# Will this change to a Trainium2 kernel pass its check?

The kernel runs 3 model parts in a row (dcn, ernie, nllbd) on the 8 cores of one Trainium2 chip. It is written with Tile and Bass and kept as a source tree under src/, which a build step joins into one file. The check builds it, runs it in the instruction-level simulator with the race detector on, and compares the outputs with a reference. The source before the change passes.

## The change

~~~diff
--- a/src/common/exchange.py
+++ b/src/common/exchange.py
@@ -8,11 +8,11 @@
         self.guard = tc.collective(replica_groups=CHIP, sems=sems, shared_outs=shared)
     def __enter__(self):
         self.c = self.guard.__enter__()
-        self.free = list(self.c.sems)
+        self.free, self.open = list(self.c.sems), []
         return self
     def __exit__(self, *args):
         return self.guard.__exit__(*args)
-    def _send(self, slot, plan):
+    def _send(self, slot, plan, done=None):
         for arm in self.tc.SwitchCoreId(POOL, n=NODE):
             moves = plan(arm.logical % 8)
             if not moves:
@@ -20,15 +20,23 @@
             routes = [Route(arm, to) for to, *_ in moves]
             scale = 2 if any(len(engines_in(r.mask)) < ENGINES for r in routes) and len({m[0] for m in moves}) == 1 else 1
             engines = share([r.mask for r in routes], [m[3] // scale for m in moves])
-            self.c.remote_dma_fused([r.transfer(m[1], m[2], e, slot) for r, m, e in zip(routes, moves, engines)])
+            transfers = [r.transfer(m[1], m[2], e, slot) for r, m, e in zip(routes, moves, engines)]
+            self.c.remote_dma_fused(transfers, local_sem=done)
+    def _full(self, plan, landing, late):
+        slot, done = self.free.pop(0), self.free.pop(0)
+        self._send(slot, plan, done)
+        self.c.wait_inc(slot, ENGINES, acquire=landing, expected_ns=late)
+        self.open.append(done)
     def swap(self, pairs, late=3000):
-        slot, each = self.free.pop(0), ENGINES // len(pairs)
-        self._send(slot, lambda rank: [(rank ^ 1, dst, src, each) for dst, src in pairs])
-        self.c.wait_inc(slot, each * len(pairs), acquire=[d for d, _ in pairs], expected_ns=late)
+        each = ENGINES // len(pairs)
+        plan = lambda rank: [(rank ^ 1, dst, src, each) for dst, src in pairs]
+        self._full(plan, [d for d, _ in pairs], late)
     def gather_half(self, dst, src, late=3000):
-        slot = self.free.pop(0)
-        self._send(slot, lambda rank: [(2 * p + rank % 2, dst(rank // 2), src, 4) for p in range(4)])
-        self.c.wait_inc(slot, 16, acquire=[dst(p) for p in range(4)], expected_ns=late)
+        plan = lambda rank: [(2 * p + rank % 2, dst(rank // 2), src, 4) for p in range(4)]
+        self._full(plan, [dst(p) for p in range(4)], late)
+    def finish(self):
+        for done in self.open:
+            self.c.wait_inc(done, ENGINES, block_collective=True)
     def scatter(self, plan, count, landing, late=3500):
         slot = self.free.pop(0)
         self._send(slot, plan)
--- a/src/dcn/deep.py
+++ b/src/dcn/deep.py
@@ -14,22 +14,29 @@
     k.stream.release(f"dcn.d1.{i}")
     at = slice(i * c.KT, (i + 1) * c.KT)
     k.exchange.swap([(k["dcn.h1p"][:, at], out[:, at])])
-def second(k, i, bank):
+def second(k, i, bank, between=None):
     out = k["dcn.h2o"] if i else k.new("dcn.h2o")
     n = c.KT // 2
     w, peer = k.stream.get("dcn.d2"), k["dcn.h1p"]
     acc = Accumulators(k, [bank], c.ROWS, n)
-    parts = [(w, 0, k["dcn.h1o"], 8), (w, 8, peer, 4), (w, 12, peer[:, 4:], 4)]
-    project(k, acc, range(n), parts, column=i * n)
+    for m in range(n):
+        parts = [(w, 0, k["dcn.h1o"], 8), (w, 8, peer, 4), (w, 12, peer[:, 4:], 4)]
+        project(k, acc, [m], parts, column=i * n)
+        if between and m == 0:
+            between()
     _relu(k, acc, out, i * n, n, "d2")
     if i:
         k.stream.release("dcn.d2")
     at = slice(i * n, (i + 1) * n)
     k.exchange.swap([(k["dcn.h2p"][:, at], out[:, at])])
-def third(k, banks):
-    w, peer = k.stream.get("dcn.d3"), k["dcn.h2p"]
-    acc = Accumulators(k, banks, 512, c.KT, used=c.ROWS)
-    project(k, acc, range(c.KT), [(w, 0, k["dcn.h2o"], 4), (w, 4, peer, 2), (w, 6, peer[:, 2:], 2)])
-    k.stream.release("dcn.d3")
-    return acc
+class Third:
+    def __init__(self, k, banks):
+        self.k, self.acc = k, Accumulators(k, banks, 512, c.KT, used=c.ROWS)
+    def own(self):
+        w = self.k.stream.get("dcn.d3")
+        project(self.k, self.acc, range(c.KT), [(w, 0, self.k["dcn.h2o"], 4)], last=False)
+    def peer(self):
+        w, peer = self.k.stream.get("dcn.d3"), self.k["dcn.h2p"]
+        project(self.k, self.acc, range(c.KT), [(w, 4, peer, 2), (w, 6, peer[:, 2:], 2)], first=False)
+        self.k.stream.release("dcn.d3")
 
--- a/src/dcn/norm.py
+++ b/src/dcn/norm.py
@@ -19,20 +19,23 @@
     k.exchange.swap([(k["dcn.stat.p"][:], stat[:])])
 def finish(k):
     nc, v = k.nc, k.dcn_vec
-    own, peer, w = k["dcn.stat.o"], k["dcn.stat.p"], k.new("dcn.small")
-    shift, var, rstd, add = (w[:, i, :] for i in range(4))
+    own, peer, w, ab = k["dcn.stat.o"], k["dcn.stat.p"], k.new("dcn.small"), k.new("dcn.ab")
+    shift, var, rstd = (w[:, i, :] for i in range(3))
     nc.vector.tensor_tensor(shift, own[:, 0, :], peer[:, 0, :], op=ALU.subtract)
     nc.vector.tensor_tensor(var, own[:, 1, :], peer[:, 1, :], op=ALU.add)
-    nc.vector.tensor_scalar(shift, shift, 0.5, None, op0=ALU.mult)
-    nc.vector.tensor_tensor(add, shift, shift, op=ALU.mult)
-    nc.vector.scalar_tensor_tensor(var, var, 0.5, add, op0=ALU.mult, op1=ALU.add)
-    norms.rstd(k, rstd, var, c.EPS)
-    nc.vector.tensor_tensor(add, shift, rstd, op=ALU.mult)
-    t = k.new("dcn.work")
-    nc.vector.tensor_tensor(t[:], k["dcn.cen"][:], _over_blocks(rstd), op=ALU.mult)
-    nc.vector.tensor_tensor(t[:], t[:], _over_blocks(add), op=ALU.add)
-    for m in range(c.KT):
-        nc.vector.tensor_scalar(t[:, m, :], t[:, m, :], v.col("g", m), v.col("d3", m), op0=ALU.mult, op1=ALU.add)
+    nc.vector.scalar_tensor_tensor(rstd, shift, 0.5, shift, op0=ALU.mult, op1=ALU.mult)
+    nc.vector.tensor_tensor(var, var, rstd, op=ALU.add)
+    norms.rstd(k, rstd, var, c.EPS, scale=0.5)
+    nc.scalar.copy(ab[:, 0, :], rstd)
+    nc.vector.scalar_tensor_tensor(ab[:, 1, :], shift, 0.5, rstd, op0=ALU.mult, op1=ALU.mult)
+    t, out = k.new("dcn.t"), k.new("dcn.work")
+    half = c.KT // 2
+    for h in range(2):
+        blocks = slice(h * half, (h + 1) * half)
+        for op, i in ((ALU.mult, 0), (ALU.add, 1)):
+            nc.vector.tensor_tensor(t[:, blocks], (t if i else k["dcn.cen"])[:, blocks], norms.over(ab[:, i, :], half), op=op)
+        for m in range(h * half, (h + 1) * half):
+            nc.scalar.activation(out[:, m, :], t[:, m, :], ACT.Identity, scale=v.col("g", m), bias=v.col("d3", m))
 def output(k, acc):
     out, t = k.new("dcn.yo"), k["dcn.work"]
     for m in range(c.KT):
--- a/src/dcn/plan.py
+++ b/src/dcn/plan.py
@@ -11,22 +11,24 @@
     ("dcn.vec.cols", (128, 36), F32, "dcn.load", "dcn.d3"),
     ("dcn.x0o", BLOCK, BF16, "dcn.load", "dcn.d2"),
     ("dcn.x0p", BLOCK, BF16, "dcn.load", "dcn.d2"),
-    ("dcn.x1o", BLOCK, BF16, "dcn.c0", "dcn.c1"),
+    ("dcn.x1o", BLOCK, BF16, "dcn.c0", "dcn.d2"),
     ("dcn.x1p", BLOCK, BF16, "dcn.load", "dcn.c1"),
     ("dcn.x2o", BLOCK, BF16, "dcn.c1", "dcn.d2"),
     ("dcn.x2p", BLOCK, BF16, "dcn.load", "dcn.d2"),
     ("dcn.x3o", BLOCK, BF16, "dcn.d2", "dcn.d2"),
-    ("dcn.h1o", (128, 2 * c.KT, c.ROWS), BF16, "dcn.d1", "dcn.d2"),
+    ("dcn.h1o", (128, 2 * c.KT, c.ROWS), BF16, "dcn.d1", "dcn.d3"),
     ("dcn.h1p", (128, 2 * c.KT, c.ROWS), BF16, "dcn.load", "dcn.d2"),
-    ("dcn.h2o", BLOCK, BF16, "dcn.d2", "dcn.d3"),
+    ("dcn.h2o", BLOCK, BF16, "dcn.d2", "ernie.qkv"),
     ("dcn.h2p", BLOCK, BF16, "dcn.load", "dcn.d3"),
     ("dcn.tmp", (128, 2, c.ROWS), BF16, "dcn.load", "dcn.d2"),
     ("dcn.cen", BLOCK, BF16, "dcn.d2", "dcn.d3"),
     ("dcn.sq", BLOCK, BF16, "dcn.d2", "dcn.d2"),
-    ("dcn.stat.o", (128, 2, c.ROWS), F32, "dcn.d2", "dcn.d3"),
+    ("dcn.stat.o", (128, 2, c.ROWS), F32, "dcn.d2", "ernie.qkv"),
     ("dcn.stat.p", (128, 2, c.ROWS), F32, "dcn.load", "dcn.d3"),
-    ("dcn.work", (128, 4, c.ROWS), F32, "dcn.d3", "dcn.d3"),
-    ("dcn.small", (128, 4, c.ROWS), F32, "dcn.d3", "dcn.d3"),
+    ("dcn.work", BLOCK, F32, "dcn.d3", "dcn.d3"),
+    ("dcn.t", BLOCK, BF16, "dcn.d3", "dcn.d3"),
+    ("dcn.ab", (128, 2, c.ROWS), BF16, "dcn.d3", "dcn.d3"),
+    ("dcn.small", (128, 3, c.ROWS), F32, "dcn.d3", "dcn.d3"),
     ("dcn.yo", BLOCK, BF16, "dcn.d3", "late.mlp"),
     ("dcn.yp", (128, c.KT, 2 * c.NEXT), BF16, "dcn.load", "ernie.qkv"),
     ("dcn.out0", (c.LEAD, c.HALF), BF16, "early.mlp", "early.mlp"),
@@ -42,5 +44,5 @@
     def d1(i):
         return Load(f"dcn.d1.{i}", shape, rows_own_first(core, w["d1"], c.HALF, slice(i * c.HALF, (i + 1) * c.HALF)))
     d2 = Load("dcn.d2", (4 * c.KT, c.HALF), rows_own_first(core, w["d2"], 2 * c.HALF, full), slots=2)
-    return [square("c0"), d1(0), d1(1), square("c1"), d2, square("c2"), square("d3")]
+    return [square("c0"), d1(0), square("c1"), d1(1), square("c2"), d2, square("d3")]
 
--- a/src/ernie/attention.py
+++ b/src/ernie/attention.py
@@ -15,15 +15,17 @@
         self.k, self.part = k, part
         self.banks = scores, turned, mixed
         self.p, self.pt, self.mo = (k.new(f"{part.name}.{n}") for n in ("p", "pt", "mo"))
-    def run(self):
+    def steps(self):
         pending = None
         for turn, s in enumerate(self.part.units):
             ps = self.scores(s, turn)
             if pending:
                 self.mix(*pending)
+                yield
             pending = (s, turn, self.weights(s, turn, ps))
         self.mix(*pending)
         self.k.exchange.swap([(self.k[f"{self.part.name}.mp"][:], self.mo[:])])
+        yield
     def scores(self, s, turn):
         k, nc, tiles = self.k, self.k.nc, s // 2 + 1
         keys = k["ernie.kvall"][:, :, 0, :].rearrange("p j (t n) -> p t j n", n=c.KEYS)
--- a/src/ernie/mlp.py
+++ b/src/ernie/mlp.py
@@ -34,15 +34,18 @@
     head = [Group(k, part, s, b) for s, b in zip(starts, pairs)]
     for g in head:
         g.project(0)
+        yield
     ready()
     for g in head:
         g.project(1)
         g.finish()
+        yield
     for i, s in enumerate(starts[len(head) :]):
         g = Group(k, part, s, pairs[i % len(pairs)])
         g.project(0)
         g.project(1)
         g.finish()
+        yield
 def down(k, part, banks):
     nc, name = k.nc, part.name
     w, hid = [k.stream.get(f"ernie.down.{i}") for i in range(3)], k[name + ".hid"]
@@ -58,5 +61,6 @@
                 nc.scalar.copy(send[:, m, :], acc(m))
         if not own:
             k.exchange.swap([(k[name + ".pp"][:], send[:])])
+        yield
     nc.vector.tensor_tensor(out[:], x[:], k[name + ".pp"][:], op=ALU.add)
 
--- a/src/ernie/plan.py
+++ b/src/ernie/plan.py
@@ -19,7 +19,7 @@
     ("ernie.sq", BOTH, BF16, QKV, QKV),
     ("ernie.r", (128, c.TOK), F32, QKV, QKV),
     ("ernie.gx", BOTH, BF16, QKV, QKV),
-    ("ernie.kv", (128, 2, c.TOK), BF16, QKV, QKV),
+    ("ernie.kv", (128, 2, c.TOK), BF16, QKV, "early.attn"),
     ("ernie.qs", (128, 2, 2, c.TOK), BF16, QKV, QKV),
     ("ernie.rope", (128, 2, 2, 2, c.TOK), BF16, QKV, QKV),
     ("ernie.kvall", (128, 4, 2, c.TOK), BF16, "dcn.load", ATTN),
--- a/src/nllbd/layer.py
+++ b/src/nllbd/layer.py
@@ -1,18 +1,21 @@
 from src.nllbd import attention, inputs, mlp, proj
 from src.nllbd import config as c
-def run(k, banks):
+def run(k, banks, fill):
     attention.buffers(k)
     x0, x1, x2, out = k["nllbd.take"], k.new("nllbd.x1"), k.new("nllbd.x2"), k.new("nllbd.out")
     inputs.norm(k, x0, "a", banks[2:4])
     attention.own(k, banks)
-    proj.output(k, 0, proj.small(k, "o"), k["nllbd.m0"], "b_o", x0, x1, banks[0])
+    fill()
+    proj.output(k, 0, proj.small(k, "o"), k["nllbd.m0"], "b_o", x0, x1, banks[0], fill)
     inputs.norm(k, x1, "c", banks[2:4])
     attention.cross(k, banks)
-    proj.output(k, 1, proj.small(k, "co"), k["nllbd.m1"], "b_co", x1, x2, banks[0])
+    fill()
+    proj.output(k, 1, proj.small(k, "co"), k["nllbd.m1"], "b_co", x1, x2, banks[0], fill)
     k.stream.release("nllbd.small")
     inputs.norm(k, x2, "m", banks[2:4])
     hidden = mlp.up(k, banks[0])
-    proj.output(k, 2, k.stream.get("nllbd.down"), hidden, "b_down", x2, out, banks[1])
+    fill()
+    proj.output(k, 2, k.stream.get("nllbd.down"), hidden, "b_down", x2, out, banks[1], fill)
     k.stream.release("nllbd.down")
     rows = k.outs[2].rearrange("(i j) f -> j i f", j=2)
     for j in range(2):
--- a/src/nllbd/proj.py
+++ b/src/nllbd/proj.py
@@ -22,10 +22,11 @@
             stop = t == tiles - 1 and i == blocks - 1
             nc.tensor.matmul(ps[:, t, :], lhsT=x[:, i, t * n : (t + 1) * n], rhs=w[:, i, :], start=False, stop=stop)
     nc.scalar.copy(out, ps[:])
-def output(k, step, w, x, bias, old, new, bank):
+def output(k, step, w, x, bias, old, new, bank, fill):
     y, landed = k["nllbd.y"][:, step, :], k[f"nllbd.y{step}"]
     rows(k, w, x, 1, bias, y.rearrange("p (t n) -> p t n", t=1), bank)
     k.exchange.gather_all(landed[:], y)
+    fill()
     landed = landed[:].rearrange("p r n -> p (r n)")
     for cols in (slice(0, 512), slice(512, 1024)):
         k.nc.vector.tensor_tensor(new[:, cols], old[:, cols], landed[:, cols], op=ALU.add)
--- a/src/schedule.py
+++ b/src/schedule.py
@@ -62,59 +62,75 @@
             load.fetch(k, x, me, [nc.sync, nc.scalar])
             k.stream.head(loads(ins, me)[:HEAD])
         consts.build(k)
-        k.exchange = stack.enter_context(Exchange(tc, sems=32, shared=shared))
+        k.exchange = stack.enter_context(Exchange(tc, sems=48, shared=shared))
         nc.scalar.preload_act_table_set(norms.TABLES)
         load.vectors(k, nc.scalar)
         stages(k, Core(nc.sync))
 def stages(k, sync):
-    nc, early, late = k.nc, ernie_config.EARLY, ernie_config.LATE
+    with k.tc.manual_schedule(engines={ET.PE, ET.Activation, ET.DVE, ET.Pool}):
+        first_layer(k, sync)
+        early, late = ernie_config.EARLY, ernie_config.LATE
+        qkv.own(k)
+        qkv.peer(k)
+        attention.values(k, 0)
+        memory.fetch(k, k.nc.sync)
+        front(k, early)
+        rest = late_steps(k, late)
+        k.nllbd_vec.turn(5)
+        nllbd_tables.mask(k)
+        memory.run(k, [6, 7])
+        done0 = dcn_out.send(k, [6, 7])
+        done1 = ernie_out.send(k, early)
+        steps = iter(FILL)
+        layer.run(k, [4, 5, 6, 7], lambda: [next(rest, None) for _ in range(next(steps))])
+        for _ in rest:
+            pass
+        store(k, 0, [(*done0, k.y0[:, :])], k.y0[:, :])
+        store(k, 1, [(*done1, k.y1[:, :]), (*k.done2, k.y1[:, :])], k.y1[:, :])
+        k.exchange.finish()
+def first_layer(k, sync):
+    nc = k.nc
     load.turn(k)
+    nllbd_tables.fetch(k, nc.scalar)
+    ernie_tables.fetch(k, Core(nc.scalar), nc.scalar)
     k.dcn_vec.turn(6)
     k.dcn_vec.add("d3", "n", dcn_config.KT)
-    ernie_tables.fetch(k, Core(nc.scalar), nc.scalar)
     k.tmp = k.new("dcn.tmp")
     cross.layer(k, 0, [0, 1])
     deep.first(k, 0, [2, 3])
     k.stream.follow(loads(k.ins, sync)[HEAD:])
+    cross.layer(k, 1, [0, 1])
     deep.first(k, 1, [4, 5])
-    cross.layer(k, 1, [0, 1])
-    deep.second(k, 0, 2)
     cross.layer(k, 2, [0, 1])
-    norm.center(k, 6)
-    deep.second(k, 1, 3)
-    norm.variance(k, 7)
+    deep.second(k, 0, 2, lambda: norm.center(k, 6))
+    deep.second(k, 1, 3, lambda: norm.variance(k, 7))
+    ernie_tables.build(k, 6)
+    last = deep.Third(k, [0, 1, 4, 5])
+    last.own()
     norm.finish(k)
-    ernie_tables.build(k, 7)
-    norm.output(k, deep.third(k, [0, 1, 4, 5]))
-    qkv.own(k)
-    qkv.peer(k)
-    attention.values(k, 0)
-    nllbd_tables.fetch(k, nc.sync)
-    memory.fetch(k, nc.sync)
-    front(k, early)
-    done0 = dcn_out.send(k, [6, 7])
-    done1 = ernie_out.send(k, early)
-    k.nllbd_vec.turn(5)
-    nllbd_tables.mask(k)
-    memory.run(k, [6, 7])
-    store(k, 0, [(*done0, k.y0[:, :])], k.y0[:, :])
-    layer.run(k, [4, 5, 6, 7])
-    attention.Attention(k, late, [(0, 1), (2, 3)], [4, 5], [6, 7]).run()
-    oproj.run(k, late, [0, 1])
-    mlp.up(k, late, [(2, 3), (4, 5), (6, 7)], lambda: oproj.peer(k, late, 0))
-    mlp.down(k, late, [[0, 1], [2, 3]])
-    ernie_out.turn(k, late, [4, 5])
-    done2 = ernie_out.send(k, late)
+    last.peer()
+    norm.output(k, last.acc)
+FILL = (3, 3, 3, 2, 4, 2)
+def late_steps(k, part):
+    yield from attention.Attention(k, part, [(0, 1)], [2], [3]).steps()
+    oproj.run(k, part, [0, 1])
+    yield
+    yield from mlp.up(k, part, [(2, 3)], lambda: oproj.peer(k, part, 0))
+    yield from mlp.down(k, part, [[0, 1], [2, 3]])
+    ernie_out.turn(k, part, [0, 1])
+    k.done2 = ernie_out.send(k, part)
     for name in ("ernie.o", *(f"ernie.{n}.{i}" for n in ("gate", "up", "down") for i in range(3))):
         k.stream.release(name)
-    store(k, 1, [(*done1, k.y1[:, :]), (*done2, k.y1[:, :])], k.y1[:, :])
 def store(k, i, waits, gathered):
     k.exchange.on_rank0(waits, [ET.SP], lambda: k.nc.sync.dma_start(out=k.outs[i][:, :], in_=gathered))
 def front(k, part):
-    attention.Attention(k, part, [(0,), (1,)], [2, 3], [4, 5]).run()
+    for _ in attention.Attention(k, part, [(0,), (1,)], [2, 3], [4, 5]).steps():
+        pass
     oproj.run(k, part, [6, 7])
-    mlp.up(k, part, [(0, 1), (2, 3)], lambda: oproj.peer(k, part, 4))
-    mlp.down(k, part, [[5], [6]])
+    for _ in mlp.up(k, part, [(0, 1), (2, 3)], lambda: oproj.peer(k, part, 4)):
+        pass
+    for _ in mlp.down(k, part, [[5], [6]]):
+        pass
     ernie_out.turn(k, part, [7])
     inputs.hand_over(k, k[part.name + ".out0"])
 
~~~

## Review

The diff moves stages() in src/schedule.py under manual_schedule and places nllbd work between the late ernie steps. How does the setup before stages() place tiles, and which names does it import or hold open around the changed hunk?

~~~text
$ cat -n src/schedule.py | sed -n '1,70p'
1	from contextlib import ExitStack
2	from concourse import mybir
3	from src.common import consts, norms
4	from src.common.arena import Arena
5	from src.common.exchange import Exchange
6	from src.common.kernel import Kernel
7	from src.common.routes import NODE
8	from src.common.spmd import Core, Fixed
9	from src.common.stream import SLOT, Stream
10	from src.dcn import config as dcn_config
11	from src.dcn import cross, deep, load, norm
12	from src.dcn import out as dcn_out
13	from src.dcn import plan as dcn_plan
14	from src.ernie import attention, mlp, oproj, qkv
15	from src.ernie import config as ernie_config
16	from src.ernie import out as ernie_out
17	from src.ernie import plan as ernie_plan
18	from src.ernie import tables as ernie_tables
19	from src.nllbd import config as nllbd_config
20	from src.nllbd import inputs, layer, memory
21	from src.nllbd import plan as nllbd_plan
22	from src.nllbd import tables as nllbd_tables
23	BF16 = mybir.dt.bfloat16
24	ET = mybir.EngineType
25	STAGES = [
26	    *("dcn.load", "dcn.c0", "dcn.d1", "dcn.c1", "dcn.d2", "dcn.d3", "ernie.qkv"),
27	    *("early.attn", "early.mlp", "nllbd.mem", "nllbd.run", "late.attn", "late.mlp"),
28	]
29	BESIDE = {
30	    "late.attn": {"early.attn", "early.mlp", "nllbd.mem", "nllbd.run"},
31	    "late.mlp": {"early.mlp", "nllbd.mem", "nllbd.run"},
32	}
33	RING = 15
34	def buffers():
35	    ring = [("ring", (128, RING * SLOT // 2), BF16, STAGES[0], STAGES[-1])]
36	    fixed = [(n, s, d, STAGES[0], STAGES[-1]) for n, s, d in consts.BUFFERS]
37	    return ring + fixed + dcn_plan.BUFFERS + ernie_plan.BUFFERS + nllbd_plan.BUFFERS
38	def shards():
39	    return dcn_config.shards() | ernie_config.shards() | nllbd_config.shards()
40	def loads(ins, core):
41	    return dcn_plan.loads(ins, core) + ernie_plan.loads(ins, core) + nllbd_plan.loads(ins, core)
42	HEAD = 10
43	def run(tc, ins, outs):
44	    nc = tc.nc
45	    k = Kernel(tc, ins, outs)
46	    with ExitStack() as stack:
47	        k.arena = Arena(tc, STAGES, buffers(), BESIDE)
48	        k.arena.open(stack)
49	        k.y0 = nc.dram_tensor("y0_rank0", [1024, 1024], BF16)
50	        k.y1 = nc.dram_tensor("y1_rank0", [768, 1024], BF16)
51	        landing = dcn_plan.SHARED + ernie_plan.SHARED + nllbd_plan.SHARED
52	        for name in landing:
53	            k.new(name)
54	        shared = [k[n][:] for n in landing] + [k.y0[:, :], k.y1[:, :]]
55	        x = load.tiles(k)
56	        k.stream = Stream(tc, k.arena.sbuf_pool, k.arena.where["ring"], RING, nc.sync)
57	        head = loads(ins, Fixed(0))[:HEAD]
58	        for one in head:
59	            k.stream.take(one)
60	        for arm in tc.SwitchCoreId([ET.SP, ET.Activation], n=NODE):
61	            me = Fixed(arm.logical % 8)
62	            load.fetch(k, x, me, [nc.sync, nc.scalar])
63	            k.stream.head(loads(ins, me)[:HEAD])
64	        consts.build(k)
65	        k.exchange = stack.enter_context(Exchange(tc, sems=32, shared=shared))
66	        nc.scalar.preload_act_table_set(norms.TABLES)
67	        load.vectors(k, nc.scalar)
68	        stages(k, Core(nc.sync))
69	def stages(k, sync):
70	    nc, early, late = k.nc, ernie_config.EARLY, ernie_config.LATE
~~~

The setup builds Arena from STAGES, buffers() and BESIDE at lines 47-48, and BESIDE already lists nllbd.run beside late.attn and late.mlp. How does src/common/arena.py, imported at line 4, turn stages and BESIDE into offsets?

~~~text
$ cat -n src/common/arena.py | sed -n '1,70p'
1	from concourse import bass, mybir
2	LIMIT = 207 * 1024
3	BANKS = 8
4	BANK_BYTES = 2048
5	def _size(shape, dtype):
6	    n = mybir.dt.size(dtype)
7	    for d in shape[1:]:
8	        n *= d
9	    return -(-n // 64) * 64
10	class Arena:
11	    def __init__(self, tc, stages, buffers, beside):
12	        self.tc, self.where, self.specs, self.when = tc, {}, {}, {}
13	        place = {name: i for i, name in enumerate(stages)}
14	        for name, shape, dtype, first, last in buffers:
15	            assert name not in self.specs, name
16	            self.specs[name] = (shape, dtype)
17	            used = set(stages[place[first] : place[last] + 1])
18	            self.when[name] = used, used.union(*(beside.get(s, ()) for s in used))
19	        self._place()
20	    def _meet(self, a, b):
21	        (a, near_a), (b, near_b) = self.when[a], self.when[b]
22	        return bool(a & near_b or b & near_a)
23	    def _place(self):
24	        size = {n: _size(*spec) for n, spec in self.specs.items()}
25	        for name in sorted(size, key=lambda n: (-size[n], n)):
26	            at = 0
27	            for lo, hi in sorted((self.where[o], self.where[o] + size[o]) for o in self.where if self._meet(o, name)):
28	                if at + size[name] <= lo:
29	                    break
30	                at = max(at, hi)
31	            self.where[name] = at
32	        self.top = max(self.where[n] + size[n] for n in size)
33	        assert self.top <= LIMIT, f"SBUF plan needs {self.top} bytes per partition: {sorted((-s, n) for n, s in size.items())[:50]}"
34	    def open(self, stack):
35	        self.sbuf_pool = stack.enter_context(self.tc.tile_pool(name="arena", bufs=1))
36	        self.psum_pool = stack.enter_context(self.tc.tile_pool(name="banks", bufs=1, space=bass.MemoryType.PSUM))
37	    def sb(self, name):
38	        shape, dtype = self.specs[name]
39	        return self.sbuf_pool.tile(list(shape), dtype, name=name.replace(".", "_"), offset=self.where[name])
40	    def bank(self, index, shape, dtype=mybir.dt.float32, name="acc"):
41	        assert _size(shape, dtype) <= BANK_BYTES and index < BANKS, (index, shape)
42	        return self.psum_pool.tile(list(shape), dtype, name=name, offset=index * BANK_BYTES)
~~~

Arena places larger buffers first, at the lowest offset free of every buffer whose stages meet, so a buffer used outside its declared stages may share bytes with another. The stages at src/schedule.py lines 25-28 place nllbd.run before late.attn. Which stages do the nllbd buffers that the moved nllbd calls use declare?

~~~text
$ cat -n src/nllbd/plan.py | sed -n '1,75p'
1	from concourse import mybir
2	from src.common.stream import Load
3	from src.nllbd import config as c
4	F32, BF16 = mybir.dt.float32, mybir.dt.bfloat16
5	ALL = (128, c.KT, c.POS)
6	WIDE = (c.POS, 1024)
7	NORMS = ("g_a", "b_a", "g_c", "b_c", "g_m", "b_m")
8	OWN = ("b_q", "b_k", "b_cq", "b_ck", "b_up")
9	BIAS_ROWS = ("b_v", "b_cv", "b_o", "b_co", "b_down")
10	ROWS = 8 * len(NORMS) + 4 + 4
11	SMALL = ("ck", "cv", "q", "k", "v", "o", "cq", "co")
12	MEM, RUN = "nllbd.mem", "nllbd.run"
13	BUFFERS = [
14	    ("nllbd.vec.rows", (ROWS, 128), BF16, "dcn.load", MEM),
15	    ("nllbd.vec.cols", (128, ROWS), F32, "dcn.load", RUN),
16	    ("nllbd.rows", (1, len(BIAS_ROWS), 128), BF16, "dcn.load", RUN),
17	    ("nllbd.tq", (c.POS, 1), F32, "dcn.load", MEM),
18	    ("nllbd.tk", (c.POS, c.POS), F32, "dcn.load", MEM),
19	    ("nllbd.mask", (c.POS, c.POS), BF16, "dcn.load", RUN),
20	    ("nllbd.mem.n", (128, c.MEM_TILES, 1024), BF16, "early.attn", MEM),
21	    ("nllbd.mem.t", (128, c.KT, c.MEM), BF16, MEM, MEM),
22	    ("nllbd.ck", (128, c.MEM), BF16, MEM, RUN),
23	    ("nllbd.cv", (128, c.MEM_TILES, c.OWN), BF16, MEM, RUN),
24	    ("nllbd.take", WIDE, BF16, "dcn.load", RUN),
25	    ("nllbd.x1", WIDE, F32, RUN, RUN),
26	    ("nllbd.x2", WIDE, F32, RUN, RUN),
27	    ("nllbd.xn", WIDE, BF16, RUN, RUN),
28	    ("nllbd.bn", (c.POS, 2, 6), F32, RUN, RUN),
29	    ("nllbd.mv", (c.POS, 4), F32, RUN, RUN),
30	    ("nllbd.h", ALL, BF16, RUN, RUN),
31	    ("nllbd.qk", (128, 2, c.POS), BF16, RUN, RUN),
32	    ("nllbd.v", (c.POS, 1, c.OWN), BF16, RUN, RUN),
33	    ("nllbd.p", (c.POS, 2, c.MEM), BF16, RUN, RUN),
34	    ("nllbd.pt", (128, 2, c.MEM_TILES, c.POS), BF16, RUN, RUN),
35	    ("nllbd.st", (c.POS, 4, 3), F32, RUN, RUN),
36	    ("nllbd.tops", (c.POS, 4, 2, 2), F32, RUN, RUN),
37	    ("nllbd.mix", (128, 2, c.POS), BF16, RUN, RUN),
38	    ("nllbd.y", (c.POS, 3, c.OWN), BF16, RUN, RUN),
39	    ("nllbd.hid", (128, 4 * c.POS), BF16, RUN, RUN),
40	    ("nllbd.out", WIDE, BF16, RUN, RUN),
41	]
42	LANDING = [
43	    *((f"nllbd.m{i}", ALL, BF16, "dcn.load", RUN) for i in range(2)),
44	    *((f"nllbd.y{i}", (c.POS, 8, c.OWN), BF16, "dcn.load", RUN) for i in range(3)),
45	    ("nllbd.hall", (128, 8, 4 * c.POS), BF16, "dcn.load", RUN),
46	]
47	BUFFERS += LANDING
48	SHARED = ["nllbd.take", *(name for name, *_ in LANDING)]
49	def loads(ins, core):
50	    w = lambda n: ins["nllbd_w_" + n].rearrange("(k p) n -> p k n", p=128)
51	    def whole(name, shape):
52	        return Load("nllbd." + name, shape, [(lambda t: t[:], w(name))])
53	    small = [(lambda t, i=i: t[:, i], w(n)) for i, n in enumerate(SMALL)]
54	    return [Load("nllbd.small", (8, 8, 128), small, slots=2), whole("up", (8, c.HIDDEN)), whole("down", (32, 128))]
~~~

The Arena lines show the overlap rule; the other half is the ernie side of it. Which stages do the early and late tiles in src/ernie/plan.py, a file with a hunk in the diff, declare, and which of them are outputs sent before memory.run in the old order and after it in the new?

~~~text
$ cat -n src/ernie/plan.py | sed -n '1,75p'
1	from concourse import mybir
2	from src.common.stream import Load, rows_own_first
3	from src.common.spmd import span
4	from src.ernie import config as c
5	F32, BF16 = mybir.dt.float32, mybir.dt.bfloat16
6	BOTH = (128, 2 * c.KT, c.TOK)
7	QKV, ATTN = "ernie.qkv", "late.attn"
8	BUFFERS = [
9	    ("ernie.vec.rows", (16, 128), BF16, "dcn.load", "dcn.d3"),
10	    ("ernie.vec.cols", (128, 16), F32, "dcn.load", "late.mlp"),
11	    ("ernie.tab.n", (c.TILE, 4, c.DIM // 2), BF16, "dcn.load", "dcn.d3"),
12	    ("ernie.tab.d", (c.TILE, 4, c.DIM), BF16, "dcn.load", "dcn.d3"),
13	    ("ernie.tab", (128, 2, c.TOK), BF16, "dcn.load", QKV),
14	    ("ernie.tabr", (128, 2, c.TOK), F32, QKV, QKV),
15	    ("ernie.turn", (128, 128), BF16, "dcn.load", QKV),
16	    ("ernie.tq", (128, 2), F32, "dcn.load", "dcn.d3"),
17	    ("ernie.tk", (128, 4, c.KEYS), F32, "dcn.load", "dcn.d3"),
18	    ("ernie.mask", (128, 2, 4, c.KEYS), BF16, "dcn.load", ATTN),
19	    ("ernie.sq", BOTH, BF16, QKV, QKV),
20	    ("ernie.r", (128, c.TOK), F32, QKV, QKV),
21	    ("ernie.gx", BOTH, BF16, QKV, QKV),
22	    ("ernie.kv", (128, 2, c.TOK), BF16, QKV, QKV),
23	    ("ernie.qs", (128, 2, 2, c.TOK), BF16, QKV, QKV),
24	    ("ernie.rope", (128, 2, 2, 2, c.TOK), BF16, QKV, QKV),
25	    ("ernie.kvall", (128, 4, 2, c.TOK), BF16, "dcn.load", ATTN),
26	    ("ernie.vt", (128, c.KEY_TILES, 4, c.KEYS), BF16, QKV, QKV),
27	    ("ernie.v", (128, c.KEY_TILES, c.DIM), BF16, QKV, ATTN),
28	    ("ernie.q", (128, c.UNITS, c.HEADS, c.ROWS), BF16, QKV, ATTN),
29	    ("ernie.st", (128, c.UNITS, 3), F32, QKV, ATTN),
30	    ("ernie.tops", (128, c.UNITS, 2, 2), F32, QKV, ATTN),
31	]
32	SHARED = ["ernie.kvall"]
33	def part_buffers(part):
34	    n, tiles, name = part.n, part.units[0] // 2 + 1, part.name
35	    block, both = (128, c.KT, n), (128, 2 * c.KT, n)
36	    attn, rest = name + ".attn", name + ".mlp"
37	    own = [
38	        ("p", (128, 3, tiles, 128), BF16, attn, attn),
39	        ("pt", (128, 2, tiles, 128), BF16, attn, attn),
40	        ("mo", (128, c.HEADS, n), BF16, attn, rest),
41	        ("x1", block, F32, rest, rest),
42	        ("x1o", block, BF16, rest, rest),
43	        ("gx", both, BF16, rest, rest),
44	        ("sq", both, BF16, rest, rest),
45	        ("r", (128, n), F32, rest, rest),
46	        ("act", (128, 3, part.group, n), BF16, rest, rest),
47	        ("hid", (128, c.MT, n), BF16, rest, rest),
48	        ("part", block, BF16, rest, rest),
49	        ("yo", block, BF16, rest, rest),
50	        *((f"out{i}", (rows, c.HALF), BF16, rest, rest) for i, rows in enumerate(part.tiles)),
51	    ]
52	    landing = [("mp", (128, c.HEADS, n), BF16), ("x1p", block, BF16), ("pp", block, BF16)]
53	    own += [(s, shape, d, "dcn.load", rest) for s, shape, d in landing]
54	    return [(f"{name}.{s}", *spec) for s, *spec in own]
55	BUFFERS += part_buffers(c.EARLY) + part_buffers(c.LATE)
56	SHARED += [f"{p.name}.{s}" for p in (c.EARLY, c.LATE) for s in ("mp", "x1p", "pp")]
57	def loads(ins, core):
58	    w = {n: ins[f"ernie_w_{n}"] for n in ("q", "k", "v", "o", "gate", "up", "down")}
59	    cut = c.HALF
60	    def cols(n, i, width=cut):
61	        return rows_own_first(core, w[n], c.HALF, slice(i * width, (i + 1) * width))
62	    both = [
63	        (lambda t, view=view, i=i: view(t[:, :, i * c.DIM : (i + 1) * c.DIM]), src)
64	        for i, n in enumerate(("k", "v"))
65	        for view, src in cols(n, 0, c.DIM)
66	    ]
67	    out = [Load("ernie.kv", (8, 2 * c.DIM), both)]
68	    out += [Load(f"ernie.q.{i}", (8, cut), cols("q", i)) for i in range(2)]
69	    out += [Load("ernie.o", (16, cut), rows_own_first(core, w["o"], 1024, slice(0, cut)), slots=2)]
70	    for i in range(c.HIDDEN // cut):
71	        out += [Load(f"ernie.{n}.{i}", (8, cut), cols(n, i)) for n in ("gate", "up")]
72	    own, other = core.halves(c.HALF)
73	    for i in range(3):
74	        rows = w["down"][i * 512 : (i + 1) * 512, :]
75	        parts = [
~~~

Early outputs of early.mlp must be live past nllbd.mem if their send moves behind memory.run, while nllbd.ck and nllbd.cv (lines 22-23) live from nllbd.mem to nllbd.run and meet no early.mlp stage. In src as a whole, where is each tile created by new(, and where is bank( used?

~~~text
$ grep -rnE 'k\.new\(|\.new\(|\.bank\(|def new|out[0-9]"|"\.out|\.guard|on_rank0|hand_over' src
src/ernie/tables.py:10:    n, tq = k.new("ernie.tab.n"), k.new("ernie.tq")
src/ernie/tables.py:27:    dup, n, tab = k.new("ernie.tab.d"), k["ernie.tab.n"], k.new("ernie.tab")
src/ernie/tables.py:30:    pt = k.arena.bank(bank, (128, 4, c.TILE), BF16, name="turn")
src/ernie/tables.py:35:    tk, mask, tq = k.new("ernie.tk"), k.new("ernie.mask"), k["ernie.tq"]
src/ernie/tables.py:40:    nc, r = k.nc, k.new("ernie.turn")
src/ernie/mlp.py:32:        k.new(f"{part.name}.{n}")
src/ernie/mlp.py:49:    send, out, x = k.new(name + ".part"), k.new(name + ".yo"), k[name + ".x1"]
src/ernie/attention.py:6:    pt = k.arena.bank(bank, (128, c.KEY_TILES, c.DIM), BF16, name="turn")
src/ernie/attention.py:7:    vt = k.new("ernie.vt")
src/ernie/attention.py:11:    k.nc.vector.tensor_copy(k.new("ernie.v")[:], pt[:])
src/ernie/attention.py:12:    k.new("ernie.st"), k.new("ernie.tops")
src/ernie/attention.py:17:        self.p, self.pt, self.mo = (k.new(f"{part.name}.{n}") for n in ("p", "pt", "mo"))
src/ernie/attention.py:34:            ps = k.arena.bank(banks[turn % len(banks)][first // 4], (128, 4, 4, c.KEYS), F32, name="score")
src/ernie/attention.py:49:        pt = k.arena.bank(turned[turn % len(turned)], (128, c.KEY_TILES, 128), BF16, name="turn")
src/ernie/attention.py:54:        out = k.arena.bank(mixed[turn % len(mixed)], (128, 128), F32, name="mix")
src/ernie/qkv.py:9:    k.new("ernie.gx"), k.new("ernie.sq")
src/ernie/qkv.py:30:    r, tab = k.new("ernie.r"), k.new("ernie.tabr")
src/ernie/qkv.py:34:    kv, copies, tmp = k.new("ernie.kv"), k.new("ernie.qs"), k.new("ernie.rope")
src/ernie/qkv.py:40:    q = k.new("ernie.q")
src/ernie/qkv.py:50:    rot = k.arena.bank(bank, (128, n, c.TOK), F32, name="rot")
src/ernie/out.py:7:        pt = k.arena.bank(banks[t], (rows, c.KT, 128), BF16, name="turn")
src/ernie/out.py:10:        k.nc.scalar.copy(k.new(f"{part.name}.out{t}")[:], pt[:].rearrange("p m f -> p (m f)"))
src/ernie/oproj.py:11:    x, xo = k.new(name + ".x1"), k.new(name + ".x1o")
src/ernie/oproj.py:17:    k.new(name + ".gx"), k.new(name + ".sq")
src/ernie/oproj.py:25:    r = k.new(name + ".r")
src/nllbd/proj.py:17:    ps = k.arena.bank(bank, (n, tiles, c.OWN), F32, name="rows")
src/nllbd/layer.py:5:    x0, x1, x2, out = k["nllbd.take"], k.new("nllbd.x1"), k.new("nllbd.x2"), k.new("nllbd.out")
src/nllbd/inputs.py:7:def hand_over(k, source):
src/nllbd/inputs.py:18:    bn, mv, xn, h = (k.new("nllbd." + n) for n in ("bn", "mv", "xn", "h"))
src/nllbd/inputs.py:28:        pt = k.arena.bank(bank, (128, 4, c.POS), mybir.dt.bfloat16, name="turn")
src/nllbd/tables.py:11:    rows, tq = k.new("nllbd.rows"), k.new("nllbd.tq")
src/nllbd/tables.py:18:    tk, m = k.new("nllbd.tk"), k.new("nllbd.mask")
src/nllbd/mlp.py:6:    w, hid = k.stream.get("nllbd.up"), k.new("nllbd.hid")
src/nllbd/memory.py:7:    n = k.new("nllbd.mem.n")
src/nllbd/memory.py:11:    nc, n, t = k.nc, k["nllbd.mem.n"], k.new("nllbd.mem.t")
src/nllbd/memory.py:13:        pt = k.arena.bank(banks[i % 2], (128, c.MEM_TILES, 128), BF16, name="turn")
src/nllbd/memory.py:17:    proj.heads(k, proj.small(k, "ck"), t, "b_ck", k.new("nllbd.ck")[:], banks[0])
src/nllbd/memory.py:18:    proj.rows(k, proj.small(k, "cv"), t, c.MEM_TILES, "b_cv", k.new("nllbd.cv")[:], banks[1])
src/nllbd/attention.py:14:        s = k.arena.bank(banks[h], (c.POS, n), F32, name="score")
src/nllbd/attention.py:20:    mixed = k.arena.bank(banks[0], (128, c.POS), F32, name="mix")
(73 lines in all)
~~~

On the dcn side, dcn_out.send moves behind memory.run in the diff and dcn.out0 is declared early.mlp only. Which tiles does src/dcn/out.py create and read, and in which order?

~~~text
$ cat -n src/dcn/out.py | sed -n '1,50p'
1	from concourse import mybir
2	from src.dcn import config as c
3	BF16 = mybir.dt.bfloat16
4	def send(k, banks):
5	    yo, tiles = k["dcn.yo"], []
6	    for i, (n, at, *_) in enumerate(c.row_tiles(0)):
7	        pt = k.arena.bank(banks[i % len(banks)], (128, c.KT, 128), BF16, name="turn")
8	        for m in range(c.KT):
9	            k.nc.tensor.transpose(pt[:n, m, :], yo[:, m, at : at + n], k.ident[:])
10	        t = k.new(f"dcn.out{i}")
11	        k.nc.scalar.copy(t[:], pt[:n].rearrange("p m f -> p (m f)"))
12	        tiles.append(t)
13	    def pieces(rank):
14	        cols = slice(rank % 2 * c.HALF, (rank % 2 + 1) * c.HALF)
15	        return [
16	            (c.rows_of(k.y0, tile, cols), t[:], share) for t, tile, share in zip(tiles, c.row_tiles(rank // 2), (4, 6, 6))
17	        ]
18	    return k.exchange.to_rank0(pieces)
~~~

src/dcn/out.py line 10 creates dcn.out tiles, early.mlp only, now after nllbd.ck and nllbd.cv. The diff also hands remote_dma_fused a local_sem counted only in finish. What does the library say local_sem does to Tile's own guard on the source tile?

~~~text
$ grep -rnE 'local_sem|block_collective' lib/concourse
(library or docs, not printed)
~~~

The grep over src gave memory.py lines 7 to 18, where nllbd.mem.n, mem.t, ck and cv are created. What does fetch write, and in what order does run overwrite bytes that early tiles may hold?

~~~text
$ cat -n src/nllbd/memory.py | sed -n '1,25p'
1	from concourse import mybir
2	from src.common import stream
3	from src.nllbd import config as c
4	from src.nllbd import proj
5	BF16 = mybir.dt.bfloat16
6	def fetch(k, engine):
7	    n = k.new("nllbd.mem.n")
8	    move = n[:], k.ins["nllbd_mem"].rearrange("(t p) f -> p t f", p=128)
9	    stream.fetch(k.tc, engine, k.tc.alloc_semaphore("nllbd_mem"), [move], [n])
10	def run(k, banks):
11	    nc, n, t = k.nc, k["nllbd.mem.n"], k.new("nllbd.mem.t")
12	    for i in range(c.KT):
13	        pt = k.arena.bank(banks[i % 2], (128, c.MEM_TILES, 128), BF16, name="turn")
14	        for j in range(c.MEM_TILES):
15	            nc.tensor.transpose(pt[:, j, :], n[:, j, i * 128 : (i + 1) * 128], k.ident[:])
16	        (nc.scalar.copy if i % 2 else nc.vector.tensor_copy)(t[:, i, :], pt[:].rearrange("p t n -> p (t n)"))
17	    proj.heads(k, proj.small(k, "ck"), t, "b_ck", k.new("nllbd.ck")[:], banks[0])
18	    proj.rows(k, proj.small(k, "cv"), t, c.MEM_TILES, "b_cv", k.new("nllbd.cv")[:], banks[1])
~~~

The opening lines of lib/concourse/open_sends.py are about a program that resets descriptor rings which a send with local_sem= may still be reading; they do not say what orders a later write of its source. memory.fetch writes nllbd.mem.n with no explicit wait. Which sizes do the constants in src give, so that overlaps of nllbd.mem.n, ck, cv and mem.t can be placed?

~~~text
$ grep -rnE '^(SLOT|ROWS|KT|MT|TOK|TILE|DIM|KEYS|KEY_TILES|UNITS|HEADS|HALF|LEAD|NEXT|POS|MEM|MEM_TILES|OWN|HIDDEN|EARLY|LATE|BLOCK|BUFFERS|BLOCKS|ENGINES|[A-Z, _]+) =|^ +(self\.)?(n|units|group|tiles)\b.*=|^    \("(ident|one|zero|const|eps|ones)|def row_tiles|dcn\.(x|out|yp|vec|load)[^"]*", \(|return \[.*range\(' src
grep: Trailing backslash
~~~

The previous pattern was refused by grep, so the sizes are still open. Which values do the uppercase constants in src give, so that the placement of nllbd.mem.n, ck, cv, mem.t and the early sources can be worked out?

~~~text
$ grep -rnE '^(SLOT|ROWS|KT|MT|TOK|TILE|DIM|KEYS|KEY_TILES|UNITS|HEADS|HALF|LEAD|NEXT|POS|MEM|MEM_TILES|OWN|HIDDEN|EARLY|LATE|BLOCK|BUFFERS|KT, .*|[A-Z]+, [A-Z, _]+) = ' src
src/ernie/config.py:3:TOK = 192
src/ernie/config.py:4:TILE = 96
src/ernie/config.py:5:HALF = 512
src/ernie/config.py:6:KT = HALF // 128
src/ernie/config.py:7:HEADS = 8
src/ernie/config.py:8:DIM = 128
src/ernie/config.py:9:ROWS = 16
src/ernie/config.py:10:UNITS = TOK // ROWS
src/ernie/config.py:11:KEYS = 32
src/ernie/config.py:12:KEY_TILES = TOK // KEYS
src/ernie/config.py:13:HIDDEN = 1536
src/ernie/config.py:14:MT = HIDDEN // 128
src/ernie/config.py:31:EARLY = Part("early", 0, 48, 6, (48,))
src/ernie/config.py:32:LATE = Part("late", 48, 144, 3, (72, 72))
src/ernie/plan.py:7:QKV, ATTN = "ernie.qkv", "late.attn"
src/ernie/plan.py:8:BUFFERS = [
src/ernie/qkv.py:7:KV, STAT, Q, ROT = 4, 5, (6, 7, 0, 1), (2, 3)
src/nllbd/config.py:1:POS = 96
src/nllbd/config.py:3:KT = 8
src/nllbd/config.py:4:DIM = 64
src/nllbd/config.py:5:HEADS = 2
src/nllbd/config.py:6:OWN = HEADS * DIM
src/nllbd/config.py:7:MEM = 384
src/nllbd/config.py:8:MEM_TILES = MEM // 128
src/nllbd/config.py:9:HIDDEN = 512
src/nllbd/plan.py:8:OWN = ("b_q", "b_k", "b_cq", "b_ck", "b_up")
src/nllbd/plan.py:10:ROWS = 8 * len(NORMS) + 4 + 4
src/nllbd/plan.py:12:MEM, RUN = "nllbd.mem", "nllbd.run"
src/nllbd/plan.py:13:BUFFERS = [
src/dcn/config.py:2:ROWS = 256
src/dcn/config.py:3:LEAD = 64
src/dcn/config.py:4:NEXT = 96
src/dcn/config.py:6:HALF = 512
src/dcn/config.py:7:KT = HALF // 128
src/dcn/plan.py:5:BLOCK = (128, c.KT, c.ROWS)
src/dcn/plan.py:6:BUFFERS = [
src/common/stream.py:3:SLOT = 8 * 1024
src/common/consts.py:4:BUFFERS = [
~~~

The constants give ring 122880 bytes, nllbd.mem.t 8*384*2 = 6144, nllbd.ck 768, early.out0 1024. Memory sharing needs the lines outside the diff too. Which sizes and stages do the remaining dcn and consts buffers have, and which units does Part give?

~~~text
$ grep -rnE '^ +[(]"(dcn.([a-gi-w]|out|y)|[^en.d])[^"]*", |^ +[*]?[(]+f"|KT.*range|^BUFFERS|^SHARED|^[A-Z]+ = |class Part|def units|return .*UNITS|range[(].*ROWS|def row_tiles|for name in|^ +[*].*dcn|OPEN|BUFFERS [+]=' src
src/ernie/config.py:2:STRIDE = 4
src/ernie/config.py:3:TOK = 192
src/ernie/config.py:4:TILE = 96
src/ernie/config.py:5:HALF = 512
src/ernie/config.py:6:KT = HALF // 128
src/ernie/config.py:7:HEADS = 8
src/ernie/config.py:8:DIM = 128
src/ernie/config.py:9:ROWS = 16
src/ernie/config.py:10:UNITS = TOK // ROWS
src/ernie/config.py:11:KEYS = 32
src/ernie/config.py:13:HIDDEN = 1536
src/ernie/config.py:14:MT = HIDDEN // 128
src/ernie/config.py:15:SCALE = 0.088388348
src/ernie/config.py:16:EPS = 1e-6
src/ernie/config.py:17:NEG = -(2.0**30)
src/ernie/config.py:19:class Part:
src/ernie/config.py:29:    def units(self):
src/ernie/config.py:30:        return list(reversed(range(self.first // ROWS, (self.first + self.n) // ROWS)))
src/ernie/config.py:31:EARLY = Part("early", 0, 48, 6, (48,))
src/ernie/config.py:32:LATE = Part("late", 48, 144, 3, (72, 72))
src/ernie/tables.py:8:ALU = mybir.AluOpType
src/ernie/tables.py:16:    rows = np.arange(c.HEADS * c.ROWS) % c.ROWS * c.STRIDE
src/ernie/mlp.py:5:ALU = mybir.AluOpType
src/ernie/mlp.py:6:ACT = mybir.ActivationFunctionType
src/ernie/plan.py:6:BOTH = (128, 2 * c.KT, c.TOK)
src/ernie/plan.py:8:BUFFERS = [
src/ernie/plan.py:32:SHARED = ["ernie.kvall"]
src/ernie/plan.py:38:        ("p", (128, 3, tiles, 128), BF16, attn, attn),
src/ernie/plan.py:39:        ("pt", (128, 2, tiles, 128), BF16, attn, attn),
src/ernie/plan.py:40:        ("mo", (128, c.HEADS, n), BF16, attn, rest),
src/ernie/plan.py:41:        ("x1", block, F32, rest, rest),
src/ernie/plan.py:42:        ("x1o", block, BF16, rest, rest),
src/ernie/plan.py:43:        ("gx", both, BF16, rest, rest),
src/ernie/plan.py:44:        ("sq", both, BF16, rest, rest),
src/ernie/plan.py:45:        ("r", (128, n), F32, rest, rest),
src/ernie/plan.py:46:        ("act", (128, 3, part.group, n), BF16, rest, rest),
src/ernie/plan.py:47:        ("hid", (128, c.MT, n), BF16, rest, rest),
src/ernie/plan.py:48:        ("part", block, BF16, rest, rest),
src/ernie/plan.py:49:        ("yo", block, BF16, rest, rest),
src/ernie/plan.py:50:        *((f"out{i}", (rows, c.HALF), BF16, rest, rest) for i, rows in enumerate(part.tiles)),
(150 lines in all)
~~~

Part.units is the reversed range, so early has tiles 2//2+1 = 2 and late 11//2+1 = 6; the dcn sizes were cut off and remain open. Which load, out and landing tiles does src/dcn/plan.py declare, the last large terms for placing early.out0, dcn.out0, nllbd.mem.t and nllbd.ck?

~~~text
$ cat -n src/dcn/plan.py | sed -n '1,47p'
1	from concourse import mybir
2	from src.common.stream import Load, rows_own_first
3	from src.dcn import config as c
4	F32, BF16 = mybir.dt.float32, mybir.dt.bfloat16
5	BLOCK = (128, c.KT, c.ROWS)
6	BUFFERS = [
7	    ("dcn.n0", (c.LEAD, 2, c.HALF), BF16, "dcn.load", "dcn.load"),
8	    ("dcn.n1", (c.NEXT, 2, c.HALF), BF16, "dcn.load", "dcn.load"),
9	    ("dcn.n2", (c.NEXT, 2, c.HALF), BF16, "dcn.load", "dcn.load"),
10	    ("dcn.vec.rows", (36, 128), BF16, "dcn.load", "dcn.load"),
11	    ("dcn.vec.cols", (128, 36), F32, "dcn.load", "dcn.d3"),
12	    ("dcn.x0o", BLOCK, BF16, "dcn.load", "dcn.d2"),
13	    ("dcn.x0p", BLOCK, BF16, "dcn.load", "dcn.d2"),
14	    ("dcn.x1o", BLOCK, BF16, "dcn.c0", "dcn.c1"),
15	    ("dcn.x1p", BLOCK, BF16, "dcn.load", "dcn.c1"),
16	    ("dcn.x2o", BLOCK, BF16, "dcn.c1", "dcn.d2"),
17	    ("dcn.x2p", BLOCK, BF16, "dcn.load", "dcn.d2"),
18	    ("dcn.x3o", BLOCK, BF16, "dcn.d2", "dcn.d2"),
19	    ("dcn.h1o", (128, 2 * c.KT, c.ROWS), BF16, "dcn.d1", "dcn.d2"),
20	    ("dcn.h1p", (128, 2 * c.KT, c.ROWS), BF16, "dcn.load", "dcn.d2"),
21	    ("dcn.h2o", BLOCK, BF16, "dcn.d2", "dcn.d3"),
22	    ("dcn.h2p", BLOCK, BF16, "dcn.load", "dcn.d3"),
23	    ("dcn.tmp", (128, 2, c.ROWS), BF16, "dcn.load", "dcn.d2"),
24	    ("dcn.cen", BLOCK, BF16, "dcn.d2", "dcn.d3"),
25	    ("dcn.sq", BLOCK, BF16, "dcn.d2", "dcn.d2"),
26	    ("dcn.stat.o", (128, 2, c.ROWS), F32, "dcn.d2", "dcn.d3"),
27	    ("dcn.stat.p", (128, 2, c.ROWS), F32, "dcn.load", "dcn.d3"),
28	    ("dcn.work", (128, 4, c.ROWS), F32, "dcn.d3", "dcn.d3"),
29	    ("dcn.small", (128, 4, c.ROWS), F32, "dcn.d3", "dcn.d3"),
30	    ("dcn.yo", BLOCK, BF16, "dcn.d3", "late.mlp"),
31	    ("dcn.yp", (128, c.KT, 2 * c.NEXT), BF16, "dcn.load", "ernie.qkv"),
32	    ("dcn.out0", (c.LEAD, c.HALF), BF16, "early.mlp", "early.mlp"),
33	    ("dcn.out1", (c.NEXT, c.HALF), BF16, "early.mlp", "early.mlp"),
34	    ("dcn.out2", (c.NEXT, c.HALF), BF16, "early.mlp", "early.mlp"),
35	]
36	SHARED = ["dcn.x1p", "dcn.x2p", "dcn.h1p", "dcn.h2p", "dcn.stat.p", "dcn.yp"]
37	def loads(ins, core):
38	    w = {n: ins[f"dcn_w_{n}"] for n in ("c0", "c1", "c2", "d1", "d2", "d3")}
39	    full, shape = slice(0, c.HALF), (2 * c.KT, c.HALF)
40	    def square(n):
41	        return Load("dcn." + n, shape, rows_own_first(core, w[n], c.HALF, full))
42	    def d1(i):
43	        return Load(f"dcn.d1.{i}", shape, rows_own_first(core, w["d1"], c.HALF, slice(i * c.HALF, (i + 1) * c.HALF)))
44	    d2 = Load("dcn.d2", (4 * c.KT, c.HALF), rows_own_first(core, w["d2"], 2 * c.HALF, full), slots=2)
45	    return [square("c0"), d1(0), d1(1), square("c1"), d2, square("c2"), square("d3")]
~~~

src/dcn/plan.py lines 7-9 give 2048 bytes for each load tile and lines 32-34 give 1024 for each dcn.out tile, which completes the main sizes; the consts sizes stay unread. Does the placement keep the moved sends, the interleaved late steps and the open sources apart?

## Verdict

1. The change keeps swap and gather_half sources open until finish, interleaves late ernie steps with nllbd, and moves the early output sends behind memory.run.
2. Late against nllbd bytes: schedule.py lines 29-32 already pair these stages, and arena.py lines 20-31 keep them apart. Closed.
3. Moved outputs, offsets above the ring: hall 0-6144, mem.n 6144-12288, mem.t 12288-18432. early.act (1728) and early.hid (1152) fill 12288-15168, the three dcn.out tiles 15168-18240, so early.out0 falls at about 46880, outside mem.t. The dcn.out tiles lie on part of the bytes of mem.t, which memory.py lines 17-18 read last. nllbd.ck and nllbd.cv work out near 70816 and 71584. No live tile is lost, by this placement.
4. Open sources: mem.n starts at early.attn (nllbd/plan.py line 20) and memory.py lines 6-9 fetch it before front; ernie.kv, now lasting to early.attn, meets it and lies apart. What orders a later write of an open source's bytes after the reads of its send was not read. This risk weighs most and stays open; later sends likely order it.
5. Banks: late steps name 0-3, layer.run names 4-7, Third holds 0, 1, 4, 5 while tables use 6. Closed by the diff.
6. Fill calls are six, as are the FILL entries. Semaphore count 48, stream ring and the norms helpers were not read and stay open, likely sound.
7. The kernel likely passes.

Forecast: passes.

## The check

~~~text
tile_stack_dcn_ernie_nllbd.py: 37 modules, 1393 lines
Relative error of output 0 in the simulator: 4.282e-03
Relative error of output 1 in the simulator: 5.238e-03
Relative error of output 2 in the simulator: 6.217e-03
1 passed
~~~

## What the pass rests on

The check passed, but a pass does not show what kept the moved and interleaved accesses apart. The BESIDE rows at src/schedule.py lines 30-31 part late tiles from nllbd.run tiles. What does the library say happens when a tile is created with offset= over one still in use?

~~~text
$ grep -rnE 'offset.*overlap|overlap.*(tile|slot|offset)|implicit.*release|release.*implicit|waiting for tile slot|potentially conflicting|use.after.release|used after' lib/concourse
(library or docs, not printed)
~~~

The grep pointed to lib/concourse/tile_autobufs.py line 3614, a live-tile overlap text, without showing whether it covers a tile placed by offset=. How do the docs describe the offset argument of a pool tile, and what becomes of the tile that held the bytes?

~~~text
$ grep -rnE 'offset=|old tile|previous tile|releas(e|ed) (by|when|at|of)|stale' docs
(library or docs, not printed)
~~~

On the library side, which lines of lib/concourse/tile_rust.pyi concern placement by offset, overlapping tiles, or reads of a tile whose bytes another tile has since taken?

~~~text
$ grep -rnE 'overlap|at `?`?offset|offset: int|stale|lifetime' lib/concourse/tile_rust.pyi
(library or docs, not printed)
~~~

The docs hits point to docs/trainium-docs/programming-models/02-tile.md lines 48 to 65, which say that tiles placed by offset may overlap and that the first write of one comes after the last use of those written before it on the same bytes. The stubs showed nothing on it. What do those docs lines say of a tile whose bytes another tile overwrites?

~~~text
$ cat -n docs/trainium-docs/programming-models/02-tile.md | sed -n '46,68p'
(library or docs, not printed)
~~~

The page answered: for tiles placed by offset in SBUF or PSUM, Tile holds back the first write of a tile for the last use of each tile written before it on the same bytes, and the compile ends in a deadlock if a single instruction reads one tile and writes another that shares its bytes. Does the changed kernel rest on the nllbd.run entries of BESIDE, lines 30-31 of src/schedule.py?

The nllbd.run entries of BESIDE make Arena keep late.attn and late.mlp tiles off the bytes of tiles declared nllbd.run alone. Without them nllbd.h likely drops to ring end plus 18432, where late.p begins. late.p is one tile for all nine late units, written from the first fill on. A later inputs.norm creates nllbd.h again, and its first write must wait for the last use of late.p, which stands behind it in the fixed engine order. The scheduler should find that wait cannot end.

~~~diff
--- a/src/schedule.py
+++ b/src/schedule.py
@@ -27,8 +27,8 @@
     *("early.attn", "early.mlp", "nllbd.mem", "nllbd.run", "late.attn", "late.mlp"),
 ]
 BESIDE = {
-    "late.attn": {"early.attn", "early.mlp", "nllbd.mem", "nllbd.run"},
-    "late.mlp": {"early.mlp", "nllbd.mem", "nllbd.run"},
+    "late.attn": {"early.attn", "early.mlp", "nllbd.mem"},
+    "late.mlp": {"early.mlp", "nllbd.mem"},
 }
 RING = 15
 def buffers():
~~~

Likely a deadlock at the build: Tile's scheduler should stop because a tile of layer.run, likely nllbd.h, and a late tile, likely late.p, wait for each other's last use. The 8 cores should never run.

~~~text
tile_stack_dcn_ernie_nllbd.py: 37 modules, 1393 lines
E   concourse.bass_interp.DeadlockException: Deadlock detected!
E   Tile nllbd_cv_12780 (needed by I-12809, InstTensorCopy from src/nllbd/proj.py:24) is waiting for a slot of tag 'offset=187840 bytes=768 bufs=1 align_bytes=32' of pool 'arena' (bufs=1); live tiles on the bytes of that tag's free slots: early_out0_12653.
E   Tile turn_12817 (needed by I-12818, InstMatmult from src/dcn/out.py:9) is waiting for a slot of tag 'offset=14336 bytes=2048 bufs=1 align_bytes=32' of pool 'banks' (bufs=1); all of that tag's slots are held by rows_12781.
E   If the tiles on a line above must be live at the same time, raise bufs= for their tag or give some of them another tag.
E   If tiles on the same bytes must be live at the same time, give one of them other bytes, for example with offset= or a larger ring window.
Core 0 deadlocked waiting for tile slot nllbd_cv_12780 (space=SB, bytes=98304, tag=Some("offset=187840 bytes=768 bufs=1 align_bytes=32_arena_95")) in I-12809
Core 0 deadlocked waiting for tile slot turn_12817 (space=PSUM, bytes=262144, tag=Some("offset=14336 bytes=2048 bufs=1 align_bytes=32_banks_98")) in I-12818
(cores stuck: [0]; every core's waits and its program are in check.log)
1 failed
~~~

## Why

The changed kernel passed with BESIDE in src/schedule.py as it stood. Without its two nllbd.run entries the build deadlocked: nllbd.cv, created in memory.run, waited for bytes held by early.out0, whose send to rank 0 the diff moves behind memory.run. The bank wanted by src/dcn/out.py:9 was held by the rows tile of memory.run. No BESIDE row pairs the stages of nllbd.cv with early.mlp, so only the offsets that Arena worked out had kept the two apart. The runs isolate neither the pairing of late tiles with nllbd.run nor the open swap sources.

The try foresaw the deadlock but named nllbd.h and late.p; the tiles were nllbd.cv and early.out0.

In these runs, the build held where nothing written between making early.out0 and its last send lay on its bytes, and deadlocked where nllbd.cv did.

Read before the verdict: src/schedule.py:1-70, src/common/arena.py:1-70, src/nllbd/plan.py:1-75, src/ernie/plan.py:1-75, src/dcn/out.py:1-50, src/nllbd/memory.py:1-25, src/dcn/plan.py:1-47.
